# Will this change to a Trainium2 kernel pass its check?

The kernel runs 3 model parts in a row (ditxl, bertb, codegen350) on the 8 cores of one Trainium2 chip. It is written with Tile and Bass and kept as a source tree under src/, which a build step joins into one file. The check builds it, runs it in the instruction-level simulator with the race detector on, and compares the outputs with a reference. The source before the change passes.

## The change

~~~diff
--- a/src/bertb/config.py
+++ b/src/bertb/config.py
@@ -3,11 +3,12 @@
 AUG = 64
 SCALE = 0.125
 EPS = 1e-5
-HC = 24
+HC = 12
+V = 2 * HC
 def pair(rank):
     return rank if rank < 6 else rank - 6
 B_V, B_O, G_A, B_A, B_DOWN, G_M, B_M, B_Q, B_K = 0, 6, 12, 18, 24, 30, 36, 42, 44
-C_GA, C_BA, C_UP, C_DOWN, ROWS = 46, 54, 62, 66, 74
+C_GA, C_BA, C_UP, ROWS = 46, 54, 62, 66
 BROWS, WQKV, WO = 18, 20, 23
-WUP, WDN = (25, 26, 27, 28), (29, 30, 31, 32)
+WUP, WDN = (25, 26), (27, 28)
 
--- a/src/bertb/ff.py
+++ b/src/bertb/ff.py
@@ -1,9 +1,16 @@
+from src.common import exchange
 from src.common.kernel import ACT, ALU
 from src.common.norm_t import Norm, affine, center, copies, mean_pe, scaled, variance
 from src.common.stream import RING
 from src.bertb import config as c
-UP, DOWN, STATS = (4, 5, 6), (7, 0), (4, 5)
-PER = c.HC // 3
+UP, OWN, OTHER, STATS = (4, 5, 6), (0, 4), (7, 5), (6, 7)
+PER = c.V // 3
+FIRST = 4
+def exchange_pair(k):
+    t, s = k.t, k.s
+    exchange.to_pair(k, [
+        (t.b_x1p[:], t.b_x1[:], s.x_pair0, [(s.bo_dve, 12)]), (t.b_shp[:], t.b_sh[:], s.x_pair1, [(s.bs_dve, 1), (s.bu_act, 4)]),
+    ])
 def up(k):
     t, s, pe, act = k.t, k.s, k.pe, k.act
     pe.wait_ge(s.rows_u, 16)
@@ -12,19 +19,20 @@
         if q == 2:
             pe.wait_ge(s.bo_dve, 5)
         for i in range(PER):
-            m = PER * q + i
+            m = (PER * q + i) % c.HC
             pe.matmul(at(q, i), t.b_up[:], t.ident[: c.HC, m : m + 1].to_broadcast([c.HC, c.L]), start=i == 0, stop=False, skip_group_check=True)
+    for n in c.WUP:
+        pe.wait_ge(k.ring[n % RING], 16 * (n // RING + 1))
     for q in range(3):
         for i in range(PER):
-            m = PER * q + i
-            if m % 6 == 0:
-                n = c.WUP[m // 6]
-                w = (t.b_wup0, t.b_wup1, t.b_wup2, t.b_wup3)[m // 6]
-                pe.wait_ge(k.ring[n % RING], 16 * (n // RING + 1))
+            v = PER * q + i
+            m, x = v % c.HC, t.b_x1 if v < c.HC else t.b_x1p
+            if v == c.HC:
+                pe.wait_ge(s.x_pair0, exchange.RECV)
             for j in range(c.KC):
-                if m == 0:
+                if v == 0:
                     pe.wait_ge(s.bo_dve, 7 + j)
-                last = pe.matmul(at(q, i), w[:, j, 128 * (m % 6) : 128 * (m % 6) + 128], t.b_x1[:, j, :], start=False, stop=j == c.KC - 1, skip_group_check=True)
+                last = pe.matmul(at(q, i), t.b_wup[:, j, 128 * m : 128 * m + 128], x[:, j, :], start=False, stop=j == c.KC - 1, skip_group_check=True)
         last.then_inc(s.bu_pe, 1)
         act.wait_ge(s.bu_pe, q + 1)
         act.activation(t.b_hid[:, PER * q : PER * q + PER, :], k.bank(UP[q])[:, : PER * c.L].rearrange("p (m l) -> p m l", l=c.L), ACT.Gelu_apprx_tanh).then_inc(s.bu_act, 1)
@@ -32,31 +40,44 @@
     t, s, dve = k.t, k.s, k.dve
     dve.wait_ge(s.bo_dve, 12)
     dve.tensor_tensor(t.b_xb[:], t.b_x1[:], t.b_cols[:, c.B_DOWN : c.B_DOWN + 6].unsqueeze(2).to_broadcast([128, c.KC, c.L]), ALU.add).then_inc(s.bd_dve, 1)
+def products(k, banks, tokens, chunks, a):
+    t = k.t
+    for f in range(3):
+        out, at = k.bank(banks[a])[:, c.L * f : c.L * f + c.L], 128 * (3 * a + f)
+        for m in chunks:
+            last = k.pe.matmul(out, t.b_wdn[:, m, at : at + 128], t.b_hid[:, c.HC * tokens + m, :], start=m == 0 and f == 0, stop=m == c.HC - 1, skip_group_check=True)
+    return last
 def down(k):
-    t, s, pe, dve = k.t, k.s, k.pe, k.dve
-    for q in range(3):
-        pe.wait_ge(s.bu_act, q + 1)
-        if q == 0:
-            pe.wait_ge(s.up_act, 10)
-        for n in ((0, 1), (2,), (3,))[q]:
-            n = c.WDN[n]
-            pe.wait_ge(k.ring[n % RING], 16 * (n // RING + 1))
-        for f in range(c.KC):
-            out = k.bank(DOWN[f // 3])[:, c.L * (f % 3) : c.L * (f % 3) + c.L]
-            for j in range(PER * q, PER * q + PER):
-                w = (t.b_wdn0, t.b_wdn1, t.b_wdn2, t.b_wdn3)[j // 6]
-                last = pe.matmul(out, w[:, j % 6, 128 * f : 128 * f + 128], t.b_hid[:, j, :], start=j == 0 and f % 3 == 0, stop=j == c.HC - 1, skip_group_check=True)
-            if q == 2 and f % 3 == 2:
-                last.then_inc(s.bd_pe, 1)
+    t, s, pe, act, dve = k.t, k.s, k.pe, k.act, k.dve
+    half = lambda banks, a: k.bank(banks[a])[:, : 3 * c.L].rearrange("p (f l) -> p f l", l=c.L)
+    for n in c.WDN:
+        pe.wait_ge(k.ring[n % RING], 16 * (n // RING + 1))
+    pe.wait_ge(s.up_act, 10)
+    pe.wait_ge(s.bu_act, 1)
+    for a in range(2):
+        products(k, OWN, 0, range(FIRST), a)
+    pe.wait_ge(s.bu_act, 3)
+    for a in range(2):
+        products(k, OTHER, 1, range(c.HC), a).then_inc(s.bd_pe, 1)
+    dve.wait_ge(s.bd_pe, 1)
+    dve.tensor_copy(t.b_sh[:, :3, :], half(OTHER, 0)).then_inc(s.bs_dve, 1)
+    act.wait_ge(s.bd_pe, 2)
+    act.copy(t.b_sh[:, 3:, :], half(OTHER, 1)).then_inc(s.bu_act, 1)
+    for a in range(2):
+        products(k, OWN, 0, range(FIRST, c.HC), a).then_inc(s.bd_pe, 1)
     dve.wait_ge(s.bd_dve, 1)
-    for g in range(2):
-        dve.wait_ge(s.bd_pe, g + 1)
-        f = slice(3 * g, 3 * g + 3)
-        out = k.bank(DOWN[g])[:, : 3 * c.L].rearrange("p (f l) -> p f l", l=c.L)
-        dve.tensor_tensor(t.b_r[:, f, :], out, t.b_xb[:, f, :], ALU.add).then_inc(s.bd_dve, 1)
+    for a in range(2):
+        f = slice(3 * a, 3 * a + 3)
+        dve.wait_ge(s.bd_pe, 3 + a)
+        dve.tensor_tensor(t.b_r[:, f, :], half(OWN, a), t.b_xb[:, f, :], ALU.add).then_inc(s.bs_dve, 1)
+    dve.wait_ge(s.x_pair1, exchange.RECV)
+    for a in range(2):
+        f = slice(3 * a, 3 * a + 3)
+        dve.wait_ge(s.bs_dve, 2 + a)
+        dve.tensor_tensor(t.b_r[:, f, :], t.b_r[:, f, :], t.b_shp[:, f, :], ALU.add).then_inc(s.bd_dve, 1)
 def ln(k):
     t, s = k.t, k.s
-    return Norm(t.b_r[:], t.b_rb[:], t.b_c[:], t.b_sq[:], t.b_rstd[:], t.b_t[:], t.eps5[:], c.D, STATS, (s.bd_pe, s.bd_dve, s.bd_act), {"pe": 2, "dve": 1, "act": 0})
+    return Norm(t.b_r[:], t.b_rb[:], t.b_c[:], t.b_sq[:], t.b_rstd[:], t.b_t[:], t.eps5[:], c.D, STATS, (s.bd_pe, s.bd_dve, s.bd_act), {"pe": 4, "dve": 1, "act": 0})
 def ln_start(k):
     m = ln(k)
     copies(k, m, 2), mean_pe(k, m, 2), center(k, m, 2)
--- a/src/bertb/load.py
+++ b/src/bertb/load.py
@@ -1,13 +1,13 @@
 from src.common.stream import issue, issue_by_rank
 from src.bertb import config as c
-ROW_DMAS = 11
+ROW_DMAS = 10
 def rows(k):
     t, sp = k.t, k.sp
     sp.wait_ge(k.s.su_pool, 9)
     for at, name, n in (
         (c.B_V, "bertb_b_v", 6), (c.B_O, "bertb_b_o", 6), (c.G_A, "bertb_g_a", 6), (c.B_A, "bertb_b_a", 6), (c.B_DOWN, "bertb_b_down", 6),
         (c.G_M, "bertb_g_m", 6), (c.B_M, "bertb_b_m", 6), (c.C_GA, "codegen350_g_a", 8), (c.C_BA, "codegen350_b_a", 8),
-        (c.C_UP, "codegen350_b_up", 4), (c.C_DOWN, "codegen350_b_down", 8),
+        (c.C_UP, "codegen350_b_up", 4),
     ):
         sp.dma_start(t.b_rows[at : at + n, :], k.ins[name].rearrange("(n p) -> n p", p=128)).then_inc(k.s.rows_b, 16)
     sp.dma_start(t.b_up[:], k.ins["bertb_b_up"].rearrange("(n p) -> n p", p=128)).then_inc(k.s.rows_u, 16)
@@ -19,13 +19,11 @@
         return small + [(t.b_wqkv[:, i], g("w_" + n)[:, at].rearrange("(k p) n -> p k n", p=128)) for i, n in enumerate("qkv")]
     issue_by_rank(k, c.BROWS, 5, mine)
     issue(k, c.WO, [(t.b_wo[:], g("w_o").rearrange("(k p) n -> p k n", p=128))])
-def cut(k, i):
-    g = lambda n: k.ins["bertb_" + n].rearrange("(k p) n -> p k n", p=128)
-    t = k.t
-    up, dn = (t.b_wup0, t.b_wup1, t.b_wup2, t.b_wup3)[i], (t.b_wdn0, t.b_wdn1, t.b_wdn2, t.b_wdn3)[i]
-    return (up[:], g("w_up")[:, :, 768 * i : 768 * i + 768]), (dn[:], g("w_down")[:, 6 * i : 6 * i + 6, :])
-def up(k, i):
-    issue(k, c.WUP[i], [cut(k, i)[0]])
-def down(k, i):
-    issue(k, c.WDN[i], [cut(k, i)[1]])
+def ff(k, first, name, tile):
+    w, n = k.ins["bertb_" + name].rearrange("(k p) n -> p k n", p=128), tile.shape[1] // 2
+    issue(k, first, [(tile[:, n * i : n * i + n], w[:, n * i : n * i + n]) for i in range(2)])
+def up(k):
+    ff(k, c.WUP[0], "w_up", k.t.b_wup)
+def down(k):
+    ff(k, c.WDN[0], "w_down", k.t.b_wdn)
 
--- a/src/bertb/plan.py
+++ b/src/bertb/plan.py
@@ -1,24 +1,21 @@
 from concourse import mybir
 from src.common.arena import run
-from src.bertb.config import D, E, FF, HC, KC, L, NT, ROWS, T
+from src.bertb.config import D, E, HC, KC, L, NT, ROWS, T, V
 BF, F32 = mybir.dt.bfloat16, mybir.dt.float32
 def columns(at):
     return run(at, ("b_rows", [ROWS, 128], BF, "load", "qkv"), ("b_cols", [128, ROWS], F32, "qkv", "cout"), ("b_up", [HC, 128], BF, "load", "bup"))
-UP, DN = [128, KC, 768], [128, 6, D]
 def first(at):
     return run(
         at,
         ("b_wqkv", [128, 3, KC, 128], BF, "load", "bqkv"), ("b_wo", [128, KC, D], BF, "load", "boproj"), ("b_pT", [128, 2, NT, T], BF, "battn", "battn"),
-        ("b_wup0", UP, BF, "load", "bup"), ("b_wup1", UP, BF, "load", "bup"),
+        ("b_wup", [128, KC, 128 * HC], BF, "load", "bup"),
     )
 def ff(at):
-    return run(at, ("b_wup2", UP, BF, "oproj", "bup"), ("b_wup3", UP, BF, "oproj", "bup"), ("b_wdn0", DN, BF, "oproj", "bdn"))
-def over_round0(at):
-    return run(at, ("b_wdn3", DN, BF, "bqkv", "bdn"))
-def over_wo(at):
-    return run(at, ("b_wdn1", DN, BF, "upc", "bdn"), ("b_wdn2", DN, BF, "upc", "bdn"), ("b_out", [L, D], BF, "bout", "bout"))
+    return run(at, ("b_wdn", [128, HC, D], BF, "oproj", "bdn"))
+def rows(at):
+    return run(at, ("b_out", [L, D], BF, "bout", "bout"))
 def over_up(at):
-    return run(at, ("b_hid", [128, HC, L], BF, "bup", "bdn"))
+    return run(at, ("b_hid", [128, V, L], BF, "bup", "bdn"))
 def acts(at):
     ch = [128, KC, L]
     return run(
@@ -31,5 +28,6 @@
         ("b_xb", ch, F32, "bqkv", "bdn"), ("b_r", ch, F32, "boproj", "bdn"), ("b_rb", ch, BF, "boproj", "bdn"), ("b_c", ch, BF, "boproj", "bdn"),
         ("b_sq", ch, BF, "boproj", "bdn"), ("b_rstd", [128, L], F32, "boproj", "bdn"), ("b_t", ch, BF, "boproj", "bdn"),
         ("b_x1", ch, BF, "boproj", "bdn"), ("b_y", ch, BF, "bdn", "bout"),
+        ("b_x1p", ch, BF, "boproj", "bdn"), ("b_sh", ch, BF, "bdn", "bdn"), ("b_shp", ch, BF, "boproj", "bdn"),
     )
 
--- a/src/codegen350/config.py
+++ b/src/codegen350/config.py
@@ -5,5 +5,5 @@
 EPS = 1e-5
 PIECE = 24
 GROUP = 8
-KEYS = (34, 35, 24, 33)
+KEYS = (30, 31, 24, 29)
 
--- a/src/codegen350/plan.py
+++ b/src/codegen350/plan.py
@@ -15,14 +15,16 @@
     return run(at, (f"c_k{i}", CACHE, BF, first, "cattn"))
 def received(at):
     return run(at, ("c_ya", [128, 8, XC, 48], BF, "boproj", "cqkv"))
-def values(at, *pieces):
-    return run(at, *((f"c_v{i}", CACHE, BF, "bout", "cattn") for i in pieces))
+def values(at, first, *pieces):
+    return run(at, *((f"c_v{i}", CACHE, BF, first, "cattn") for i in pieces))
 def wo(at):
-    return run(at, ("c_wo", [128, 2, D], BF, "bout", "cout"))
+    return run(at, ("c_wo", [128, 2, D], BF, "battn", "cout"))
 def wqkv(at):
     return run(at, ("c_wqkv", [128, 3, KC, 128], BF, "bup", "cqkv"))
-def weights(at):
-    return run(at, ("c_wup", [128, KC, 512], BF, "bdn", "cattn"), ("c_wdn", [128, 4, D], BF, "bdn", "cout"))
+def wup(at):
+    return run(at, ("c_wup", [128, KC, 512], BF, "oproj", "cattn"))
+def wdn(at):
+    return run(at, ("c_wdn", [128, 4, D], BF, "bout", "cout"))
 def acts(at):
     f, x, h = "bdn", [128, XC, B], [128, B]
     return run(
--- a/src/common/exchange.py
+++ b/src/common/exchange.py
@@ -6,6 +6,16 @@
     k.pool.remote_dma_broadcast_einops(every, mine, sem, sent or k.s.sent, repeat=pattern)
 def scatter(k, every, mine, sem, pattern, sent=None):
     k.pool.remote_dma_broadcast_einops(every, mine, sem, sent or k.s.sent, rearrange=pattern)
+def to_pair(k, sends):
+    for arm in k.pool.switch_core_id(n=128):
+        there = logical_to_physical_core_id(arm.logical ^ 1)
+        mask = get_dma_mask_from_physical(logical_to_physical_core_id(arm.logical), there)
+        assert bin(mask).count("1") == RECV
+        peer = CoreAddress.from_physical(there)
+        for dst, src, sem, waits in sends:
+            for w, n in waits:
+                k.pool.wait_ge(w, n)
+            k.pool.remote_dma(dst, src, sem, k.s.sent_pair, peer.pnc, peer.rid, mask)
 def to_rank0(k, dst_of, src, sem, sent, own):
     for arm in k.pool.switch_core_id(n=128):
         rank = arm.logical % 8
--- a/src/common/sems.py
+++ b/src/common/sems.py
@@ -1,6 +1,6 @@
 from src.common.stream import NAMES as STREAM
 COMMON = (
-    "su_pool su_fix enda got0 end1 got1 end end2 late_q late_u late_f late_v sent sent_h2 sent_ff sent0 own0 sent1 "
+    "su_pool su_fix enda got0 end1 got1 end end2 late_q late_u late_f late_v sent sent_h2 sent_ff sent_pair sent0 own0 sent1 "
     "own1 sent2 own2 at_pe at_max at_row at_exp at_pv at_mix"
 ).split()
 DITXL = (
@@ -11,7 +11,7 @@
 ).split()
 BERTB = (
     "rows_b rows_u bc_pe bc_dve bf_dve x_hand0 x_hand1 bq_pe bq_act bq_dve x_bmix bo_pe bo_dve bo_act bu_pe bu_act "
-    "bd_pe bd_dve bd_act br_pe br_act x_y1_0"
+    "bd_pe bd_dve bd_act bs_dve br_pe br_act x_pair0 x_pair1 x_y1_0"
 ).split()
 CODEGEN350 = (
     "rows_c cr_pe cr_dve ck_pe ck_act ck_dve x_hand_c cl_pe cl_dve cl_act cq_pe cq_dve cq_act cs_pe cs_dve cs_act "
--- a/src/main.py
+++ b/src/main.py
@@ -16,6 +16,7 @@
         spec[layer + "_w_up"] = (None, ALL)
         spec[layer + "_b_up"] = (ALL,)
         spec[layer + "_w_down"] = (ALL, None)
+    spec["bertb_w_up"], spec["bertb_b_up"], spec["bertb_w_down"] = (None, "hbm"), ("hbm",), ("hbm", None)
     spec["codegen350_w_o"] = (ALL, None)
     spec["codegen350_k_past"] = (None, ALL, None, None)
     spec["codegen350_v_past"] = (None, ALL, None, None)
--- a/src/plan.py
+++ b/src/plan.py
@@ -14,31 +14,30 @@
 C_CONSTS, EARLY_AT = c.consts(at)
 EARLY, MIDDLE_AT = d.early(EARLY_AT)
 D_FF, b_ff_at = d.ff(EARLY_AT)
-B_FF, k0_at = b.ff(b_ff_at)
+B_FF, c_wup_at = b.ff(b_ff_at)
+C_WDN, _ = c.wdn(b_ff_at)
+C_WUP, k0_at = c.wup(c_wup_at)
 K0, k0_end = c.key(k0_at, 0, "oproj")
-B_ROUND0, round0_end = b.over_round0(EARLY_AT)
-C_RECEIVED, received_end = c.received(round0_end)
-C_WO, _ = c.wo(EARLY_AT)
-C_WEIGHTS, weights_end = c.weights(b_ff_at)
+V3, _ = c.values(EARLY_AT, "bqkv", 3)
+C_RECEIVED, received_end = c.received(EARLY_AT + 9216)
 MIDDLE, ROWS_AT = d.middle(MIDDLE_AT)
 ff_at = MIDDLE_AT + 20736
-B_OVER_WO, over_wo_end = b.over_wo(MIDDLE_AT)
-V012, _ = c.values(MIDDLE_AT, 0, 1, 2)
-V3, _ = c.values(b_ff_at + 18432, 3)
-C_VALUES = C_RECEIVED + V012 + V3 + C_WO
+V012, v_end = c.values(MIDDLE_AT, "upc", 0, 1, 2)
+B_ROWS, over_wo_end = b.rows(v_end)
 B_OVER_UP, k1_at = b.over_up(ff_at)
 K1, k1_end = c.key(k1_at, 1, "bup")
 ROWS, FIRST_AT = d.rows(ROWS_AT)
 B_ACTS, acts_end = b.acts(ROWS_AT)
+C_WO, _ = c.wo(ROWS_AT)
 B_FIRST, k2_at = b.first(FIRST_AT)
 C_WQKV, _ = c.wqkv(FIRST_AT)
 C_ACTS, c_acts_end = c.acts(FIRST_AT + 13824)
 K2, k3_at = c.key(k2_at, 2, "load")
 K3, end = c.key(k3_at, 3, "load")
-PLAN = CONST + D_COLS + B_COLS + C_CONSTS + EARLY + D_FF + B_FF + C_VALUES + C_WEIGHTS + MIDDLE + B_ROUND0 + B_OVER_WO + B_OVER_UP
-PLAN += C_WQKV + ROWS + B_ACTS + B_FIRST + C_ACTS + K0 + K1 + K2 + K3
+PLAN = CONST + D_COLS + B_COLS + C_CONSTS + EARLY + D_FF + B_FF + C_WDN + C_WUP + V3 + C_RECEIVED + MIDDLE + V012 + B_ROWS + B_OVER_UP
+PLAN += ROWS + B_ACTS + C_WO + B_FIRST + C_WQKV + C_ACTS + K0 + K1 + K2 + K3
 FREE = END - BASE - end
-assert received_end <= EARLY_AT + 2 * 6912 and k0_end <= MIDDLE_AT and weights_end <= k0_at and over_wo_end <= ff_at and k1_end <= ff_at + 10368
+assert received_end <= EARLY_AT + 2 * 6912 and k0_end <= MIDDLE_AT and over_wo_end <= ff_at and k1_end <= ff_at + 10368
 assert c_acts_end <= k2_at and acts_end <= FIRST_AT, (c_acts_end - k2_at, acts_end - FIRST_AT)
 assert FREE >= 0, FREE
 LOADED = {"late_f": {"c_wdn", "c_wo"}, "late_v": {"c_v0", "c_v1", "c_v2", "c_v3"}}
--- a/src/schedule.py
+++ b/src/schedule.py
@@ -73,7 +73,7 @@
     up.late(k, 3, 1, 0, 4)
     boproj.ln_start(k)
     up.late(k, 3, 1, 4)
-    boproj.ln_end(k)
+    boproj.ln_end(k), ff.exchange_pair(k)
     up.late(k, 4, 0)
     k.act.preload_act_table(ACT.Gelu_apprx_tanh)
     up.gelu(k, 1, 2, 3), up.gelu(k, 1, 3, 1), up.gelu(k, 1, 4, 0)
@@ -173,6 +173,7 @@
         k.sp.nop().then_inc(s.end2, 1)
         k.pool.wait_ge(s.sent, 10 * exchange.SENT)
         k.pool.wait_ge(s.sent_h2, 6 * exchange.SENT)
+        k.pool.wait_ge(s.sent_pair, 2 * exchange.SENT)
         k.pool.wait_ge(s.sent_ff, 6 * exchange.SENT)
     store((k.outs[2].rearrange("t (r f) -> t r f", r=8), t.c_y[:]))
 
--- a/src/stream_order.py
+++ b/src/stream_order.py
@@ -9,25 +9,19 @@
     b.first(k)
     b.rows(k)
     g.keys(k, 2)
-    b.up(k, 0), b.up(k, 1)
     g.rows(k)
     wait(s.x_mix0, RECV)
-    wait(s.at_pv, 2)
-    b.up(k, 2), b.up(k, 3)
-    wait(s.x_h2_02, RECV)
-    b.down(k, 0)
+    b.up(k)
     wait(s.x_hand1, RECV)
-    wait(s.op1_pe, 4)
-    b.down(k, 1), b.down(k, 2)
-    wait(s.rd_pe, 3)
-    b.down(k, 3), g.keys(k, 3)
+    b.down(k)
+    g.keys(k, 3)
     wait(s.x_bmix, RECV)
     g.keys(k, 0)
     wait(s.bo_pe, 3)
     g.qkv(k)
     wait(s.up_pe, 10)
     g.keys(k, 1)
-    wait(s.bd_pe, 2)
+    wait(s.op1_pe, 4)
     g.values(k, 0)
     wait(s.x_hand_c, RECV)
     g.ff(k, 0)
~~~

## Review

The change reworks the bertb feed-forward into pairs of cores and moves many tiles in src/plan.py. What order do the phases take in src/schedule.py, and where does bertb ff stand?

~~~text
$ cat -n src/schedule.py | sed -n '1,80p'
1	from concourse import mybir
2	from src.bertb import ff, qkv as bqkv
3	from src.bertb import heads as bheads
4	from src.bertb import oproj as boproj
5	from src.bertb import out as bout
6	from src.codegen350 import ff as cff
7	from src.codegen350 import keys, rot, scores
8	from src.codegen350 import qkv as cqkv
9	from src import stream_order as stream
10	from src.codegen350.load import COUNTS
11	from src.plan import FIRST, LOADED, SCORES, SECOND, SUM
12	from src.common import exchange, setup
13	from src.common.warm import warm
14	from src.ditxl import columns, down, heads, ln1, load, mod, oproj, out, own, qkv, up
15	BF, ACT = mybir.dt.bfloat16, mybir.ActivationFunctionType
16	def first_vectors(k):
17	    mod.silu(k)
18	    load.short_rows(k)
19	    columns.first_biases(k, 6)
20	    mod.first(k, 7)
21	    load.late_rows(k)
22	def start(k):
23	    k.act.preload_act_table_set("exp_and_others")
24	    setup.constants(k)
25	    load.early(k)
26	    qkv.fixed(k)
27	    mod.cond(k, 7)
28	    k.act.preload_act_table_set("natural_log_exp_and_others")
29	    ln1.ln1(k, lambda: first_vectors(k), lambda: mod.first_total(k, 7))
30	    mod.first_columns(k, 7)
31	    mod.apply_first(k)
32	def ditxl(k):
33	    heads.run(k)
34	    oproj.send_mix(k)
35	    mod.second_total(k, 4)
36	    own.own_rows(k, 4)
37	    bqkv.columns(k, 4)
38	    oproj.turn(k, 0), oproj.project(k, 0)
39	    oproj.turn(k, 1)
40	    oproj.ln2_start(k, 0)
41	    oproj.project(k, 1, 0, 1)
42	    oproj.ln2_end(k, 0), oproj.send_h2(k, 0)
43	    oproj.project(k, 1, 1)
44	    up.up(k, 0, 0, 2)
45	    oproj.ln2_start(k, 1)
46	    up.up(k, 0, 2)
47	    oproj.ln2_end(k, 1), oproj.send_h2(k, 1)
48	    k.act.preload_act_table(ACT.Gelu_apprx_tanh)
49	    up.up(k, 1), up.up(k, 2)
50	    bqkv.fixed(k)
51	    down.residual(k, 0)
52	    down.down(k, 0, 0, 3), down.send(k, 0, 0)
53	    down.down(k, 0, 3, 6), down.send(k, 0, 1)
54	    down.down(k, 0, 6, 7)
55	    down.total(k, 0, 0), bqkv.hand_over(k, 0)
56	    down.down(k, 0, 7, 8)
57	    down.total(k, 0, 1), bqkv.hand_over(k, 1)
58	    down.down(k, 0, 8, 9), down.send(k, 0, 2)
59	    rot.ranks(k), rot.masks(k), rot.rotation(k, 3)
60	    for m in range(2):
61	        up.late(k, m, m + 1), up.gelu(k, 1, m, m + 1)
62	    k.act.preload_act_table_set("natural_log_exp_and_others")
63	    k.pe.wait_ge(k.s.cr_dve, rot.COLUMNS)
64	def bertb(k):
65	    bqkv.products(k), bqkv.empty(k)
66	    bheads.run(k, lambda: (down.total(k, 0, 2), boproj.residual(k)), lambda: up.late(k, 2, 3, 0, 3), lambda: up.late(k, 2, 3, 3, 6), lambda: up.late(k, 2, 3, 6))
67	    boproj.send_mix(k, 8)
68	    k.pe.wait_ge(k.s.at_mix, 8)
69	    k.pe.wait_ge(k.s.up_act, 7)
70	    keys.turns(k, 0, (6, 7, 2))
71	    boproj.project(k)
72	    keys.turned(k, k.pe, 3)
73	    up.late(k, 3, 1, 0, 4)
74	    boproj.ln_start(k)
75	    up.late(k, 3, 1, 4)
76	    boproj.ln_end(k)
77	    up.late(k, 4, 0)
78	    k.act.preload_act_table(ACT.Gelu_apprx_tanh)
79	    up.gelu(k, 1, 2, 3), up.gelu(k, 1, 3, 1), up.gelu(k, 1, 4, 0)
80	    ff.up(k), ff.residual(k)
~~~

What does the second part of src/schedule.py schedule after the late up products, including bertb down and codegen350?

~~~text
$ cat -n src/schedule.py | sed -n '80,159p'
80	    ff.up(k), ff.residual(k)
81	    k.act.preload_act_table_set("natural_log_exp_and_others")
82	    ff.down(k)
83	    down.down(k, 1, 0, 1)
84	    ff.ln_start(k)
85	    down.down(k, 1, 1, 2)
86	    ff.ln_end(k), rot.zeros(k)
87	    cqkv.hand_over(k)
88	    k.pool.wait_ge(k.s.x_hand_c, exchange.RECV)
89	    down.down(k, 1, 2, 3), down.send(k, 1, 0)
90	    keys.turns(k, 3, (6, 7, 0))
91	    down.down(k, 1, 3, 5)
92	    k.pe.wait_ge(k.s.bd_act, 4)
93	    out.rows(k, 0)
94	    keys.turned(k, k.pe, 6)
95	    down.residual(k, 1)
96	def codegen350(k):
97	    cqkv.ln_start(k)
98	    down.down(k, 1, 5, 6), down.send(k, 1, 1)
99	    cqkv.ln_end(k)
100	    k.pe.wait_ge(k.s.cl_act, 2)
101	    k.pe.wait_ge(k.s.dn_dve, 15)
102	    keys.turns(k, 6, (6, 7, 2))
103	    k.pe.wait_ge(k.s.ro_act, 2)
104	    keys.turned(k, k.pe, 8)
105	    cqkv.products(k)
106	    keys.turns(k, 9, (5, 1, 3))
107	    keys.turned(k, k.pe, 9)
108	    down.down(k, 1, 6, 7)
109	    k.pe.wait_ge(k.s.cq_act, 2)
110	    bout.rows(k, 7)
111	    keys.turned(k, k.pe, 12)
112	    down.down(k, 1, 7, 9), down.send(k, 1, 2)
113	def codegen350_scores(k):
114	    k.act.preload_act_table(ACT.Gelu_apprx_tanh)
115	    k.pe.wait_ge(k.s.dn_dve, 17)
116	    cff.up(k, 0, 2)
117	    keys.turned(k, k.pe, 12)
118	    scores.scores(k)
119	    cff.up(k, 2, 4), cff.gelu(k)
120	    k.act.preload_act_table_set("natural_log_exp_and_others")
121	    k.pe.wait_ge(k.s.cq_dve, 4)
122	    for p in range(3):
123	        down.total(k, 1, p)
124	    out.rows(k, 1)
125	def codegen350_end(k):
126	    scores.maximum(k)
127	    scores.exps(k)
128	    cff.share_start(k)
129	    cff.share_down(k, 0)
130	    k.pe.wait_ge(k.s.ro_act, 4)
131	    scores.values(k)
132	    cff.share_down(k, 1)
133	    cff.share(k)
134	def program(k):
135	    tc, nc, s, t = k.tc, k.nc, k.s, k.t
136	    k.y0 = [nc.dram_tensor(f"y0_rows{u}", [384, 1152], BF) for u in range(2)]
137	    k.y1 = nc.dram_tensor("y1_rows", [384, 768], BF)
138	    def store(*pairs):
139	        for arm in tc.SwitchCoreId([mybir.EngineType.SP], n=128):
140	            if arm.logical % 8 == 0:
141	                for out, src in pairs:
142	                    nc.sync.dma_start(out, src)
143	    used = lambda names: [v[:] for n, v in vars(t).items() if n in names]
144	    first = {(s.enda, 1): used(FIRST) + [k.psum[:]], (s.got0, 1): [k.y0[0][:, :], k.y1[:, :]]}
145	    for n, tensors in LOADED.items():
146	        first[getattr(s, n), COUNTS[n]] = used(tensors)
147	    with tc.tile_critical(name="layers", done=first):
148	        stream.stream(k)
149	        start(k)
150	        ditxl(k)
151	        bertb(k)
152	        codegen350(k)
153	        k.dve.wait_ge(s.ck_act, 6)
154	        k.dve.wait_ge(s.cq_act, 2)
155	        k.dve.memset(t.c_nm[:], 0.0).then_inc(s.enda, 1)
156	        exchange.wait_rank0(k.sp, [s.x_y0_0], 1, s.sent0, s.own0)
157	        exchange.wait_rank0(k.sp, [s.x_y1_0], 1, s.sent1, s.own1)
158	        k.sp.nop().then_inc(s.got0, 1)
159	    store((k.outs[0][384:768, :], k.y0[0][:, :]), (k.outs[1][:, :], k.y1[:, :]))
~~~

The schedule lines showed ff.down at line 82, then down.down(1, 0, 1), ff.ln_start and out.rows behind bd_act 4. The hazards are shared PSUM banks 0 and 4 to 7, bytes of c_wdn, counts of bd_pe, bs_dve and bu_act, and gpsimd queue blocking. What does old src/bertb/ff.py do?

~~~text
$ cat -n src/bertb/ff.py | sed -n '1,65p'
1	from src.common.kernel import ACT, ALU
2	from src.common.norm_t import Norm, affine, center, copies, mean_pe, scaled, variance
3	from src.common.stream import RING
4	from src.bertb import config as c
5	UP, DOWN, STATS = (4, 5, 6), (7, 0), (4, 5)
6	PER = c.HC // 3
7	def up(k):
8	    t, s, pe, act = k.t, k.s, k.pe, k.act
9	    pe.wait_ge(s.rows_u, 16)
10	    at = lambda q, i: k.bank(UP[q])[:, c.L * i : c.L * i + c.L]
11	    for q in range(3):
12	        if q == 2:
13	            pe.wait_ge(s.bo_dve, 5)
14	        for i in range(PER):
15	            m = PER * q + i
16	            pe.matmul(at(q, i), t.b_up[:], t.ident[: c.HC, m : m + 1].to_broadcast([c.HC, c.L]), start=i == 0, stop=False, skip_group_check=True)
17	    for q in range(3):
18	        for i in range(PER):
19	            m = PER * q + i
20	            if m % 6 == 0:
21	                n = c.WUP[m // 6]
22	                w = (t.b_wup0, t.b_wup1, t.b_wup2, t.b_wup3)[m // 6]
23	                pe.wait_ge(k.ring[n % RING], 16 * (n // RING + 1))
24	            for j in range(c.KC):
25	                if m == 0:
26	                    pe.wait_ge(s.bo_dve, 7 + j)
27	                last = pe.matmul(at(q, i), w[:, j, 128 * (m % 6) : 128 * (m % 6) + 128], t.b_x1[:, j, :], start=False, stop=j == c.KC - 1, skip_group_check=True)
28	        last.then_inc(s.bu_pe, 1)
29	        act.wait_ge(s.bu_pe, q + 1)
30	        act.activation(t.b_hid[:, PER * q : PER * q + PER, :], k.bank(UP[q])[:, : PER * c.L].rearrange("p (m l) -> p m l", l=c.L), ACT.Gelu_apprx_tanh).then_inc(s.bu_act, 1)
31	def residual(k):
32	    t, s, dve = k.t, k.s, k.dve
33	    dve.wait_ge(s.bo_dve, 12)
34	    dve.tensor_tensor(t.b_xb[:], t.b_x1[:], t.b_cols[:, c.B_DOWN : c.B_DOWN + 6].unsqueeze(2).to_broadcast([128, c.KC, c.L]), ALU.add).then_inc(s.bd_dve, 1)
35	def down(k):
36	    t, s, pe, dve = k.t, k.s, k.pe, k.dve
37	    for q in range(3):
38	        pe.wait_ge(s.bu_act, q + 1)
39	        if q == 0:
40	            pe.wait_ge(s.up_act, 10)
41	        for n in ((0, 1), (2,), (3,))[q]:
42	            n = c.WDN[n]
43	            pe.wait_ge(k.ring[n % RING], 16 * (n // RING + 1))
44	        for f in range(c.KC):
45	            out = k.bank(DOWN[f // 3])[:, c.L * (f % 3) : c.L * (f % 3) + c.L]
46	            for j in range(PER * q, PER * q + PER):
47	                w = (t.b_wdn0, t.b_wdn1, t.b_wdn2, t.b_wdn3)[j // 6]
48	                last = pe.matmul(out, w[:, j % 6, 128 * f : 128 * f + 128], t.b_hid[:, j, :], start=j == 0 and f % 3 == 0, stop=j == c.HC - 1, skip_group_check=True)
49	            if q == 2 and f % 3 == 2:
50	                last.then_inc(s.bd_pe, 1)
51	    dve.wait_ge(s.bd_dve, 1)
52	    for g in range(2):
53	        dve.wait_ge(s.bd_pe, g + 1)
54	        f = slice(3 * g, 3 * g + 3)
55	        out = k.bank(DOWN[g])[:, : 3 * c.L].rearrange("p (f l) -> p f l", l=c.L)
56	        dve.tensor_tensor(t.b_r[:, f, :], out, t.b_xb[:, f, :], ALU.add).then_inc(s.bd_dve, 1)
57	def ln(k):
58	    t, s = k.t, k.s
59	    return Norm(t.b_r[:], t.b_rb[:], t.b_c[:], t.b_sq[:], t.b_rstd[:], t.b_t[:], t.eps5[:], c.D, STATS, (s.bd_pe, s.bd_dve, s.bd_act), {"pe": 2, "dve": 1, "act": 0})
60	def ln_start(k):
61	    m = ln(k)
62	    copies(k, m, 2), mean_pe(k, m, 2), center(k, m, 2)
63	def ln_end(k):
64	    m, t = ln(k), k.t
65	    variance(k, m, 2), scaled(k, m, 2), affine(k, m, 2, t.b_y[:], t.b_cols[:, c.G_M : c.G_M + 6], t.b_cols[:, c.B_M : c.B_M + 6])
~~~

The stream order decides when weights load over old tiles. What does src/stream_order.py wait for before each load?

~~~text
$ cat -n src/stream_order.py | sed -n '1,37p'
1	from src.bertb import load as b
2	from src.codegen350 import load as g
3	from src.common.exchange import RECV
4	from src.ditxl import load as d
5	def stream(k):
6	    s, wait = k.s, k.sp.wait_ge
7	    d.first(k)
8	    d.second(k)
9	    b.first(k)
10	    b.rows(k)
11	    g.keys(k, 2)
12	    b.up(k, 0), b.up(k, 1)
13	    g.rows(k)
14	    wait(s.x_mix0, RECV)
15	    wait(s.at_pv, 2)
16	    b.up(k, 2), b.up(k, 3)
17	    wait(s.x_h2_02, RECV)
18	    b.down(k, 0)
19	    wait(s.x_hand1, RECV)
20	    wait(s.op1_pe, 4)
21	    b.down(k, 1), b.down(k, 2)
22	    wait(s.rd_pe, 3)
23	    b.down(k, 3), g.keys(k, 3)
24	    wait(s.x_bmix, RECV)
25	    g.keys(k, 0)
26	    wait(s.bo_pe, 3)
27	    g.qkv(k)
28	    wait(s.up_pe, 10)
29	    g.keys(k, 1)
30	    wait(s.bd_pe, 2)
31	    g.values(k, 0)
32	    wait(s.x_hand_c, RECV)
33	    g.ff(k, 0)
34	    for i in range(1, 4):
35	        g.values(k, i)
36	    g.ff(k, 1), g.out(k)
37	    wait(s.late_v, 64)
~~~

The stream order names g.keys, g.qkv, g.values and g.ff. What does src/codegen350/load.py issue in each?

~~~text
$ grep -rnE . src/codegen350/load.py
1:from src.common.stream import issue
2:from src.codegen350 import config as c
3:def rows(k):
4:    t, sp, g = k.t, k.sp, lambda n: k.ins["codegen350_" + n]
5:    for dst, src in ((t.c_cs[:, 0, :], g("cos")[:, :]), (t.c_cs[:, 1, :], g("sin")[:, :]), (t.c_bdn[:], g("b_down").rearrange("(a d) -> a d", a=1))):
6:        sp.dma_start(dst, src).then_inc(k.s.rows_c, 16)
7:def piece(k, name, i, tile):
8:    src = k.ins["codegen350_" + name][c.PIECE * i : c.PIECE * (i + 1)]
9:    return tile[:], src.rearrange("b h (p two) e -> (h p) b (two e)", two=2)
10:def keys(k, i):
11:    issue(k, c.KEYS[i], [piece(k, "k_past", i, (k.t.c_k0, k.t.c_k1, k.t.c_k2, k.t.c_k3)[i])])
12:COUNTS = {"late_f": 48, "late_v": 64}
13:def qkv(k):
14:    for i, n in enumerate("qkv"):
15:        k.sp.dma_start(k.t.c_wqkv[:, i], k.ins["codegen350_w_" + n].rearrange("(k p) n -> p k n", p=128)).then_inc(k.s.late_q, 16)
16:def ff(k, i):
17:    dst, name = ((k.t.c_wup, "w_up"), (k.t.c_wdn, "w_down"))[i]
18:    k.sp.dma_start(dst[:], k.ins["codegen350_" + name].rearrange("(k p) n -> p k n", p=128)).then_inc((k.s.late_u, k.s.late_f)[i], 16)
19:def values(k, i):
20:    k.sp.dma_start(*piece(k, "v_past", i, (k.t.c_v0, k.t.c_v1, k.t.c_v2, k.t.c_v3)[i])).then_inc(k.s.late_v, 16)
21:def out(k):
22:    src = k.ins["codegen350_w_o"].rearrange("(h e) n -> e h n", h=2)
23:    for i in range(2):
24:        k.sp.dma_start(k.t.c_wo[64 * i : 64 * i + 64], src).then_inc(k.s.late_f, 16)
~~~

New STATS banks are 6 and 7, while src/schedule.py line 90 gives keys.turns banks 6, 7 and 0 with no wait shown. Which engines read the stats banks in src/common/norm_t.py, and with which counts?

~~~text
$ cat -n src/common/norm_t.py | sed -n '1,46p'
1	from src.common.kernel import ACT, ALU
2	class Norm:
3	    def __init__(self, r, rb, c, sq, rstd, t, eps, width, banks, sems, base, sums=None):
4	        self.r, self.rb, self.c, self.sq, self.rstd, self.t, self.eps, self.width = r, rb, c, sq, rstd, t, eps, width
5	        self.banks, self.pe, self.dve, self.act, self.base = banks, *sems, base
6	        self.chunks, self.tokens = r.shape[1], r.shape[2]
7	        self.sums = list(range(self.chunks)) if sums is None else sums
8	def copies(k, m, groups):
9	    n = m.chunks // groups
10	    for g in range(groups):
11	        k.act.wait_ge(m.dve, m.base["dve"] + g + 1)
12	        k.act.copy(m.rb[:, n * g : n * g + n, :], m.r[:, n * g : n * g + n, :]).then_inc(m.act, 1)
13	def mean_pe(k, m, groups):
14	    n = m.chunks // groups
15	    ps = k.bank(m.banks[0])[:, : m.tokens]
16	    for i, j in enumerate(m.sums):
17	        if i < m.chunks and i % n == 0:
18	            k.pe.wait_ge(m.act, m.base["act"] + i // n + 1)
19	        last = k.pe.matmul(ps, k.t.ones[:], m.rb[:, j, :], start=i == 0, stop=i == len(m.sums) - 1)
20	    last.then_inc(m.pe, 1)
21	def center(k, m, groups):
22	    shape = [128, m.chunks, m.tokens]
23	    ps = k.bank(m.banks[0])[:, : m.tokens].unsqueeze(1).to_broadcast(shape)
24	    k.dve.wait_ge(m.pe, m.base["pe"] + 1)
25	    k.dve.wait_ge(m.dve, m.base["dve"] + groups)
26	    k.dve.scalar_tensor_tensor(m.c, ps, 1.0 / m.width, m.r, ALU.mult, ALU.subtract, reverse1=True).then_inc(m.dve, 1)
27	    k.act.wait_ge(m.dve, m.base["dve"] + groups + 1)
28	    k.act.activation(m.sq, m.c, ACT.Square, scale=float(m.width) ** -0.5).then_inc(m.act, 1)
29	def variance(k, m, groups):
30	    ps = k.bank(m.banks[1])[:, : m.tokens]
31	    k.pe.wait_ge(m.act, m.base["act"] + groups + 1)
32	    for i, j in enumerate(m.sums):
33	        last = k.pe.matmul(ps, k.t.ones[:], m.sq[:, j, :], start=i == 0, stop=i == len(m.sums) - 1)
34	    last.then_inc(m.pe, 1)
35	    k.act.wait_ge(m.pe, m.base["pe"] + 2)
36	    k.act.activation(m.rstd, ps, ACT.Ln, bias=m.eps).then_inc(m.act, 1)
37	    k.act.wait_ge(m.act, m.base["act"] + groups + 2)
38	    k.act.activation(m.rstd, m.rstd, ACT.Exp, scale=-0.5).then_inc(m.act, 1)
39	def scaled(k, m, groups):
40	    k.dve.wait_ge(m.act, m.base["act"] + groups + 3)
41	    k.dve.tensor_mul(m.t, m.c, m.rstd.unsqueeze(1).to_broadcast([128, m.chunks, m.tokens])).then_inc(m.dve, 1)
42	def affine(k, m, groups, out, gain, bias, of=None):
43	    k.dve.wait_ge(m.dve, m.base["dve"] + groups + 2)
44	    for j in range(out.shape[1]):
45	        i = j if of is None else of[j]
46	        k.dve.tensor_scalar(out[:, j, :], m.t[:, i, :], gain[:, j : j + 1], bias[:, j : j + 1], ALU.mult, ALU.add).then_inc(m.dve, 1)
~~~

The norm lines show the scalar engine reading the second stats bank at Ln, counted bd_act 4. On the other side stands the key transposition on banks 6, 7 and 0. What does src/codegen350/keys.py wait for before writing a bank?

~~~text
$ cat -n src/codegen350/keys.py | sed -n '1,34p'
1	from src.common.kernel import BF
2	from src.common.stream import RING
3	from src.codegen350 import config as c
4	GROUPS = c.B // c.GROUP
5	def tile(k, b):
6	    t = k.t
7	    return (t.c_k0, t.c_k1, t.c_k2, t.c_k3)[b // c.PIECE], b % c.PIECE
8	def key_t(k, b):
9	    v, i = tile(k, b)
10	    return v[:, i, :]
11	ORDER = (6, 7, 8, 9, 10, 11, 0, 1, 2, 3, 4, 5)
12	def turn(k, r, bank):
13	    s, pe, engine = k.s, k.pe, (k.act, k.dve)[r % 2]
14	    first = c.GROUP * ORDER[r]
15	    v, i = tile(k, first)
16	    if i == 0:
17	        n = c.KEYS[first // c.PIECE]
18	        pe.wait_ge(k.ring[n % RING], 16 * (n // RING + 1))
19	    ps = k.bank(bank, dt=BF)
20	    for b in range(c.GROUP):
21	        last = pe.transpose(ps[:, 128 * b : 128 * b + 128], v[:, i + b, :], k.t.ident[:])
22	    last.then_inc(s.ck_pe, 1)
23	    engine.wait_ge(s.ck_pe, r + 1)
24	    out, src = v[:, i : i + c.GROUP, :], ps.rearrange("p (b n) -> p b n", n=128)
25	    if engine is k.act:
26	        engine.copy(out, src).then_inc(s.ck_act, 1)
27	    else:
28	        engine.tensor_copy(out, src).then_inc(s.ck_dve, 1)
29	def turns(k, first, banks):
30	    for i, bank in enumerate(banks):
31	        turn(k, first + i, bank)
32	def turned(k, engine, n):
33	    engine.wait_ge(k.s.ck_act, (n + 1) // 2)
34	    engine.wait_ge(k.s.ck_dve, n // 2)
~~~

Turn r=4 writes bank 7 from the tensor engine without a wait for Ln. Which banks, waits and sends does src/ditxl/down.py use for unit 1?

~~~text
$ cat -n src/ditxl/down.py | sed -n '1,53p'
1	from src.common import exchange
2	from src.common.kernel import ALU
3	from src.common.stream import RING
4	from src.ditxl import config as c
5	BANKS = ((0, 4, 5), (2, 3, 1))
6	SUM_BANKS = ((6, 7, 6), (1, 2, 1))
7	def down(k, u, first, last_chunk):
8	    t, s, pe, dve = k.t, k.s, k.pe, k.dve
9	    if first == 0:
10	        if u == 0:
11	            for i in (c.WDN, c.WDN + 1):
12	                pe.wait_ge(k.ring[i % RING], 16 * (i // RING + 1))
13	            pe.wait_ge(s.op1_act, 6)
14	        else:
15	            dve.wait_ge(s.sent_ff, 3 * exchange.SENT)
16	    for m in range(first, last_chunk):
17	        if m >= 3:
18	            pe.wait_ge(s.dn_dve, 9 * u + m - 2)
19	        ps = k.bank(BANKS[u][m % 3])[:, :384]
20	        for j, n in enumerate(c.CHUNKS):
21	            if m == 0:
22	                pe.wait_ge(s.up_act, 5 * u + j + 1)
23	            mm = pe.matmul(ps, t.d_wdn[:n, j, 128 * m : 128 * m + 128], t.d_hid[:n, j, :], start=j == 0, stop=j == 4)
24	        mm.then_inc(s.dn_pe, 1)
25	        dve.wait_ge(s.dn_pe, 9 * u + m + 1)
26	        dve.tensor_copy(t.d_part[:, :, m, :], ps.rearrange("p (s l) -> p s l", s=8)).then_inc(s.dn_dve, 1)
27	def send(k, u, p):
28	    t, s, f = k.t, k.s, slice(3 * p, 3 * p + 3)
29	    k.pool.wait_ge(s.dn_dve, 9 * u + 3 * p + 3)
30	    exchange.scatter(k, (t.d_pr0, t.d_pr1)[u][:, :, f, :], t.d_part[:, :, f, :], getattr(s, f"x_ff_{u}{p}"), "R p S m l -> S p R m l", s.sent_ff)
31	def residual(k, u):
32	    t, dve = k.t, k.dve
33	    dve.tensor_tensor(t.d_r[:, u], t.d_r[:, u], t.d_mbd[:].unsqueeze(2).to_broadcast([128, c.KC, c.L]), ALU.add).then_inc(k.s.rd_dve, 1)
34	def total(k, u, p):
35	    t, s, pe, dve = k.t, k.s, k.pe, k.dve
36	    ps = k.bank(SUM_BANKS[u][p])[:, : 3 * c.L]
37	    f = slice(3 * p, 3 * p + 3)
38	    pe.wait_ge(getattr(s, f"x_ff_{u}{p}"), exchange.RECV)
39	    if u == 0:
40	        pe.wait_ge(s.up_act, 5)
41	    else:
42	        pe.wait_ge(s.dn_dve, 18)
43	    if p == 2:
44	        pe.wait_ge(s.rd_dve, 10 * u + 4)
45	    for r in range(8):
46	        mm = pe.matmul(ps, t.ident[:], (t.d_pr0, t.d_pr1)[u][:, r, f, :], start=r == 0, stop=r == 7)
47	    mm.then_inc(s.rd_pe, 1)
48	    dve.wait_ge(s.rd_pe, 3 * u + p + 1)
49	    if p == 0:
50	        dve.wait_ge(s.rd_dve, 10 * u + 1)
51	    for m in range(3):
52	        j = 3 * p + m
53	        dve.scalar_tensor_tensor(t.d_y[:, u, j, :], ps[:, c.L * m : c.L * m + c.L], t.d_mod[:, 3, j : j + 1], t.d_r[:, u, j, :], ALU.mult, ALU.add).then_inc(s.rd_dve, 1)
~~~

The hand-over after ff.ln_end stands between the variance products and the turns on banks 6, 7 and 0. What do cqkv.hand_over and its neighbours in src/codegen350/qkv.py put on each engine?

~~~text
$ cat -n src/codegen350/qkv.py | sed -n '1,59p'
1	from src.common import exchange
2	from src.common.kernel import ALU
3	from src.common.norm_t import Norm, affine, center, mean_pe, scaled, variance
4	from src.codegen350 import config as c
5	BANKS = {"q": 4, "k": 6, "v": 7, "qr": 0, "kr": 6}
6	STATS = (6, 7)
7	def hand_over(k):
8	    k.pool.wait_ge(k.s.bd_dve, 11)
9	    exchange.gather(k, k.t.c_ya[:], k.t.b_y[:], k.s.x_hand_c, "R p k l -> S p R k l")
10	def ln(k):
11	    t, s = k.t, k.s
12	    base = {"pe": 0, "dve": 1, "act": -1}
13	    return Norm(t.c_x[:], t.c_x[:], t.c_c[:], t.c_sq[:], t.c_rstd[:], t.c_t[:], t.eps5[:], c.D, STATS, (s.cl_pe, s.cl_dve, s.cl_act), base, c.SUMS)
14	def ln_start(k):
15	    t, s, m = k.t, k.s, ln(k)
16	    k.dve.wait_ge(s.x_hand_c, exchange.RECV)
17	    for i in range(2):
18	        k.dve.tensor_copy(t.c_x[:, :, 48 * i : 48 * i + 48], t.c_ya[:, 6 + i, :, :]).then_inc(s.cl_dve, 1)
19	    k.pe.wait_ge(s.cl_dve, 2)
20	    mean_pe(k, m, 1), center(k, m, 1)
21	def ln_end(k):
22	    t, s, m = k.t, k.s, ln(k)
23	    variance(k, m, 1), scaled(k, m, 1)
24	    affine(k, m, 1, t.c_hT[:], t.b_cols[:, 46:54], t.b_cols[:, 54:62], [j % c.XC for j in range(c.KC)])
25	    k.dve.tensor_scalar(t.c_xm[:], t.c_x[:], t.c_first[:], None, ALU.mult).then_inc(s.cl_dve, 1)
26	def products(k):
27	    t, s, pe, dve, act = k.t, k.s, k.pe, k.dve, k.act
28	    for i, n in enumerate("qkv"):
29	        ps = k.bank(BANKS[n])[:, : c.B]
30	        if i == 0:
31	            pe.wait_ge(s.late_q, 48)
32	        for j in range(c.KC):
33	            if i == 0:
34	                pe.wait_ge(s.cl_dve, 5 + j)
35	            last = pe.matmul(ps, t.c_wqkv[:, i, j, :], t.c_hT[:, j, :], start=j == 0, stop=j == c.KC - 1)
36	        last.then_inc(s.cq_pe, 1)
37	    act.wait_ge(s.cq_pe, 3)
38	    for h in range(2):
39	        act.copy(t.c_v[:, h, :], k.bank(BANKS["v"])[64 * h : 64 * h + 64, : c.B]).then_inc(s.cq_act, 1)
40	    qr = k.bank(BANKS["qr"])[:, : 4 * c.B].rearrange("p (i b) -> p i b", i=4)
41	    kr = k.bank(BANKS["kr"])[:, : 2 * c.B].rearrange("p (h b) -> p h b", h=2)
42	    dve.wait_ge(s.cq_pe, 1)
43	    dve.tensor_copy(t.c_q[:], k.bank(BANKS["q"])[:, : c.B]).then_inc(s.cq_dve, 1)
44	    pe.wait_ge(s.cq_dve, 1)
45	    for i in range(4):
46	        last = pe.matmul(qr[:, i, :], t.c_rot4[:, i, :], t.c_q[:], start=True, stop=True)
47	    last.then_inc(s.cq_pe, 1)
48	    dve.wait_ge(s.cq_pe, 2)
49	    dve.tensor_copy(t.c_k[:], k.bank(BANKS["k"])[:, : c.B]).then_inc(s.cq_dve, 1)
50	    dve.wait_ge(s.cq_pe, 4)
51	    dve.tensor_copy(t.c_qbd[:], qr).then_inc(s.cq_dve, 1)
52	    pe.wait_ge(s.cq_dve, 2)
53	    for h in range(2):
54	        last = pe.matmul(kr[:, h, :], t.c_rot4[:, 2 * h, :], t.c_k[:], start=True, stop=True)
55	    last.then_inc(s.cq_pe, 1)
56	    dve.wait_ge(s.cq_pe, 5)
57	    dve.wait_ge(s.cq_dve, 3)
58	    own = t.c_qbd[:64].rearrange("p (h r) b -> p h r b", h=2)[:, :, 0, :]
59	    dve.tensor_mul(t.c_z[:], own, kr[:64]).then_inc(s.cq_dve, 1)
~~~

Another call between variance and the turns is rot.zeros in src/codegen350/rot.py. Which engine does it use, and what does it wait for?

~~~text
$ cat -n src/codegen350/rot.py | sed -n '1,45p'
1	from src.common.kernel import ALU
2	def ranks(k):
3	    t, s, dve = k.t, k.s, k.dve
4	    for arm in dve.switch_core_id(n=128):
5	        one = 1.0 if arm.logical % 8 == 0 else 0.0
6	        dve.memset(t.c_first[:], one).then_inc(s.cr_dve, 1)
7	        dve.memset(t.c_fr[:], one).then_inc(s.cr_dve, 1)
8	def masks(k):
9	    t, s, dve = k.t, k.s, k.dve
10	    for out, value in (
11	        (t.c_rot4[:], 0.0), (t.c_row[:, 0, :], 1.0), (t.c_row[:, 1, :], 0.0), (t.c_one[:], 1.0), (t.c_hrow[:, 0, 0:64], 1.0), (t.c_hrow[:, 1, 64:128], 1.0),
12	        (t.c_hrow[:, 0, 64:128], 0.0), (t.c_hrow[:, 1, 0:64], 0.0),
13	    ):
14	        dve.memset(out, value).then_inc(s.cr_dve, 1)
15	def rotation(k, bank):
16	    t, s, dve, pe = k.t, k.s, k.dve, k.pe
17	    dve.wait_ge(s.rows_c, 48)
18	    dve.wait_ge(s.cr_dve, 10)
19	    for h in range(2):
20	        for odd in range(2):
21	            at = slice(64 * h + odd, 64 * h + 32, 2)
22	            dve.tensor_copy(t.c_row[:, 0, at], t.c_cs[:, 0, :]).then_inc(s.cr_dve, 1)
23	            dve.tensor_scalar(t.c_row[:, 1, at], t.c_cs[:, 1, :], -1.0 if odd else 1.0, None, ALU.mult).then_inc(s.cr_dve, 1)
24	    pe.wait_ge(s.cr_dve, 18)
25	    ps = k.bank(bank)[:, 0:2]
26	    for i in range(2):
27	        last = pe.matmul(ps[:, i : i + 1], t.c_row[:, i, :], t.c_one[:], start=True, stop=True)
28	    last.then_inc(s.cr_pe, 1)
29	    pairs = t.ident[:].rearrange("p (a two) -> p a two", two=2)
30	    dve.wait_ge(s.cr_pe, 1)
31	    dve.tensor_copy(t.c_csc[:], ps).then_inc(s.cr_dve, 1)
32	    dve.tensor_copy(t.c_swap[:, :, 0], pairs[:, :, 1]).then_inc(s.cr_dve, 1)
33	    dve.tensor_copy(t.c_swap[:, :, 1], pairs[:, :, 0]).then_inc(s.cr_dve, 1)
34	    dve.wait_ge(s.cr_dve, 21)
35	    dve.tensor_scalar(t.c_swap[:], t.c_swap[:], t.c_csc[:, 1:2], None, ALU.mult).then_inc(s.cr_dve, 1)
36	    dve.wait_ge(s.cr_dve, 22)
37	    swapped = t.c_swap[:].rearrange("p a two -> p (a two)")
38	    dve.scalar_tensor_tensor(t.c_rot[:], t.ident[:], t.c_csc[:, 0:1], swapped, ALU.mult, ALU.add).then_inc(s.cr_dve, 1)
39	    dve.wait_ge(s.cr_dve, 23)
40	    for i in range(4):
41	        h, r = i // 2, i % 2
42	        dve.tensor_copy(t.c_rot4[:, i, 64 * r : 64 * r + 64], t.c_rot[:, 64 * h : 64 * h + 64]).then_inc(s.cr_dve, 1)
43	def zeros(k):
44	    k.dve.memset(k.t.c_p[:], 0.0).then_inc(k.s.cr_dve, 1)
45	COLUMNS, ROT = 19, 27
~~~

There is no tensor-engine wait between variance and turn r=4 that covers the read by Ln. Does the check report the race on PSUM bank 7?

## Verdict

1. The change halves the bertb hidden width per core, exchanges b_x1 and b_sh within a pair, and moves STATS of ff.py from banks (4, 5) to (6, 7).
2. Counts: the own additions count on bs_dve, the final ones raise bd_dve to 2 and 3, base pe is 4; norm_t.py lines 11, 24 and 35 fit.
3. Memory: b_wdn follows x_hand1, c_wdn follows x_hand_c and bd_dve 11 (codegen350/qkv.py line 8).
4. Queue: gpsimd waits for bs_dve 1 and bu_act 4, which need, besides the w_down loads and up_act 10, the earlier b_x1 send; no cycle found.
5. Main risk: variance writes bank 7 and the scalar engine reads it with Ln (norm_t.py line 36), counted bd_act 4. schedule.py line 90 then runs keys.turns(k, 3, (6, 7, 0)); turn r=4 makes the tensor engine write bank 7. keys.py line 18 waits only for a load, at r=3. down.down(k, 1, 2, 3) adds no tensor-engine wait. The wait for bd_act 4 stands at line 92, after the turns. Before, STATS were banks 4 and 5, so the turns met no such reader.
6. Nothing orders Ln's read with that write: data race. Bank 6 is closed by bd_act 3, bank 0 by the copies.

Forecast: data race.

## The check

~~~text
tile_stack_ditxl_bertb_codegen350.py: 43 modules, 1892 lines
E   concourse.bass_interp.WorkerRaceCondition: Worker process crashed during simulation: 1 (exit code 1), 2 (exit code 1), 3 (exit code 1), 4 (exit code 1), 5 (exit code 1), 6 (exit code 1), 7 (exit code 1), 8 (exit code 1)
E   Worker 1 raised bass_rust.PsumBankConflict: PSUM bank conflict (core 0): PE WRITE(banks) and the earlier Activation READ(banks) both use PSUM bank 7, partitions 0-31, and nothing orders them: the earlier instruction is Activation instruction #90 and engine PE is only synchronized with Activation instructions through #89. Two engines may not access one 2048-byte PSUM bank within the same 32-partition quadrant at the same time, reads included and whether or not their bytes overlap (here partitions 0-127 on Activation and 0-127 on PE): the bank is one single-ported RAM per partition and the hardware does not arbitrate. On trn2 the NEFF runs to completion and NRT reports TRAINIUM_NC_ERROR_TYPE_PSUM_COLLISION (NRT_EXEC_COMPLETED_WITH_ERR, code 1004), a colliding read can return corrupted data and a colliding Activation or DVE write is mostly dropped; measured for every pairing of a PE write, an Activation read or write and a DVE read or write in one block, clean across quadrants and across banks. Order the two with a semaphore wait, or put them on different banks. (neuron-cc's schedul
E   Prior Instruction I-4788 : ACT Activation wait:S[bd_pe]>=6 out=[dt.float32@timed_kernel/b_rstd_205_set:[[48, 128], [1, 48]]] in=[dt.float32@banks_set+3584:[[4096, 128], [1, 48]], dt.float32@timed_kernel/eps5_98_set:[[1, 128], [1, 1]], 1, 0] func=ActivationFunctionType.Ln  update:S[bd_act]++1 layer=timed_kernel
E   Current Instruction I-4824 :  PE Matmult out=[dt.bfloat16@banks_set+7168:[[8192, 128], [1, 128]]] in=[dt.bfloat16@timed_kernel/ident_94_set:[[128, 128], [1, 128]], dt.bfloat16@timed_kernel/c_k3_247_set+1024:[[3072, 128], [1, 128]]] start_tensor_calc=True stop_tensor_calc=True is_transpose=True tile_size=(128, 128) tile_position=(0, 0)  layer=timed_kernel
E   Prior READ AP: PhysicalAccessPattern(ap=[[4096, 128], [1, 48]], offset=3584, dtype=dt.float32, dynamic_ap_info=None, memref='banks', memsetref='banks_set', shape_register=None, bass_ap=None)
E   Current WRITE AP: PhysicalAccessPattern(ap=[[8192, 128], [1, 128]], offset=7168, dtype=dt.bfloat16, dynamic_ap_info=None, memref='banks', memsetref='banks_set', shape_register=None, bass_ap=None)
E   Prior Instruction Traceback:
E     File "test_sim_stack_ditxl_bertb_codegen350.py", line 1161, in test_tile_stack_ditxl_bertb_codegen350
E       _rtest()
E     File "test_sim_stack_ditxl_bertb_codegen350.py", line 867, in test_tile_stack_ditxl_bertb_codegen350
E       _ret = tile_stack_ditxl_bertb_codegen350_kernel(tc, ins, outs)
E     File "src/main.py:28, in tile_stack_ditxl_bertb_codegen350_kernel
E       schedule__program(k)
E     File "src/schedule.py:151, in schedule__program
E       schedule__bertb(k)
E     File "src/schedule.py:86, in schedule__bertb
E       bertb_ff__ln_end(k), codegen350_rot__zeros(k)
E     File "src/bertb/ff.py:86, in bertb_ff__ln_end
E       common_norm_t__variance(k, m, 2), common_norm_t__scaled(k, m, 2), common_norm_t__affine(k, m, 2, t.b_y[:], t.b_cols[:, bertb_config__G_M : bertb_config__G_M + 6], t.b_cols[:, bertb_config__B_M : bertb_config__B_M + 6])
E     File "src/common/norm_t.py:36, in common_norm_t__variance
E       k.act.activation(m.rstd, ps, common_kernel__ACT.Ln, bias=m.eps).then_inc(m.act, 1)
E   Current Instruction Traceback:
E     File "test_sim_stack_ditxl_bertb_codegen350.py", line 1161, in test_tile_stack_ditxl_bertb_codegen350
E       _rtest()
E     File "test_sim_stack_ditxl_bertb_codegen350.py", line 867, in test_tile_stack_ditxl_bertb_codegen350
E       _ret = tile_stack_ditxl_bertb_codegen350_kernel(tc, ins, outs)
E     File "src/main.py:28, in tile_stack_ditxl_bertb_codegen350_kernel
E       schedule__program(k)
E     File "src/schedule.py:151, in schedule__program
E       schedule__bertb(k)
E     File "src/schedule.py:90, in schedule__bertb
E       codegen350_keys__turns(k, 3, (6, 7, 0))
E     File "src/codegen350/keys.py:31, in codegen350_keys__turns
E       codegen350_keys__turn(k, first + i, bank)
E     File "src/codegen350/keys.py:21, in codegen350_keys__turn
E       last = pe.transpose(ps[:, 128 * b : 128 * b + 128], v[:, i + b, :], k.t.ident[:])
E   (The other workers' errors are in this exception's `raised`, and on stderr.)
1 failed
~~~

## Finding the cause

The check reported the PSUM conflict on bank 7 between Ln at norm_t.py line 36 and the transpose at keys.py line 21, as the trace said. Which banks does out.rows in src/ditxl/out.py take at schedule.py line 93, so that the wait for bd_act 4 may stand before the turns and still cover it?

~~~text
$ cat -n src/ditxl/out.py | sed -n '1,16p'
1	from src.common import exchange
2	from src.common.kernel import BF
3	from src.ditxl import config as c
4	BANKS = ((4, 5), (1, 2))
5	def rows(k, u):
6	    t, s, pe, act = k.t, k.s, k.pe, k.act
7	    pe.wait_ge(s.rd_dve, 10 * u + 10)
8	    for i, (b, f0, n) in enumerate(((BANKS[u][0], 0, 5), (BANKS[u][1], 5, 4))):
9	        ps = k.bank(b, dt=BF)[: c.L, :]
10	        for f in range(n):
11	            last = pe.transpose(ps[:, 128 * f : 128 * f + 128], t.d_y[:, u, f0 + f, :], t.ident[:])
12	        last.then_inc(s.ro_pe, 1)
13	        act.wait_ge(s.ro_pe, 2 * u + i + 1)
14	        act.copy(t.d_out[:, u, 128 * f0 : 128 * (f0 + n)], ps[:, : 128 * n]).then_inc(s.ro_act, 1)
15	    k.pool.wait_ge(s.ro_act, 2 * u + 2)
16	    exchange.to_rank0(k, lambda r: k.y0[u][c.L * r : c.L * (r + 1), :], t.d_out[:, u, :], *((s.x_y0_0, s.sent0, s.own0), (s.x_y0_1, s.sent2, s.own2))[u])
~~~

What does src/schedule.py hold between ff.down and out.rows?

~~~text
$ cat -n src/schedule.py | sed -n '80,112p'
80	    ff.up(k), ff.residual(k)
81	    k.act.preload_act_table_set("natural_log_exp_and_others")
82	    ff.down(k)
83	    down.down(k, 1, 0, 1)
84	    ff.ln_start(k)
85	    down.down(k, 1, 1, 2)
86	    ff.ln_end(k), rot.zeros(k)
87	    cqkv.hand_over(k)
88	    k.pool.wait_ge(k.s.x_hand_c, exchange.RECV)
89	    down.down(k, 1, 2, 3), down.send(k, 1, 0)
90	    keys.turns(k, 3, (6, 7, 0))
91	    down.down(k, 1, 3, 5)
92	    k.pe.wait_ge(k.s.bd_act, 4)
93	    out.rows(k, 0)
94	    keys.turned(k, k.pe, 6)
95	    down.residual(k, 1)
96	def codegen350(k):
97	    cqkv.ln_start(k)
98	    down.down(k, 1, 5, 6), down.send(k, 1, 1)
99	    cqkv.ln_end(k)
100	    k.pe.wait_ge(k.s.cl_act, 2)
101	    k.pe.wait_ge(k.s.dn_dve, 15)
102	    keys.turns(k, 6, (6, 7, 2))
103	    k.pe.wait_ge(k.s.ro_act, 2)
104	    keys.turned(k, k.pe, 8)
105	    cqkv.products(k)
106	    keys.turns(k, 9, (5, 1, 3))
107	    keys.turned(k, k.pe, 9)
108	    down.down(k, 1, 6, 7)
109	    k.pe.wait_ge(k.s.cq_act, 2)
110	    bout.rows(k, 7)
111	    keys.turned(k, k.pe, 12)
112	    down.down(k, 1, 7, 9), down.send(k, 1, 2)
~~~

ditxl/out.py takes banks 4 and 5 for unit 0, and schedule.py holds the wait for bd_act 4 at line 92, two lines after the turns that need it. A wait that stands earlier on the tensor engine still holds at line 93. Does the check pass once that wait precedes keys.turns?

The message names a PSUM bank conflict on bank 7: the scalar engine's Ln (norm_t.py line 36, on core 0, instruction 90 of that engine) reads the bank, and the tensor engine's transpose (keys.py line 21) writes it while knowing that engine only through instruction 89. The change set STATS in src/bertb/ff.py to (6, 7) instead of (4, 5), so variance puts its sum in bank 7, next in line for keys.turns(k, 3, (6, 7, 0)) at schedule.py line 90. Ln counts bd_act 4. The tensor engine waits for that count only at schedule.py line 92, after the turns, a place that was right for out.rows on banks 4 and 5. Placed before the turns, the wait would order the two.

~~~diff
--- a/src/schedule.py
+++ b/src/schedule.py
@@ -87,9 +87,9 @@
     cqkv.hand_over(k)
     k.pool.wait_ge(k.s.x_hand_c, exchange.RECV)
     down.down(k, 1, 2, 3), down.send(k, 1, 0)
+    k.pe.wait_ge(k.s.bd_act, 4)
     keys.turns(k, 3, (6, 7, 0))
     down.down(k, 1, 3, 5)
-    k.pe.wait_ge(k.s.bd_act, 4)
     out.rows(k, 0)
     keys.turned(k, k.pe, 6)
     down.residual(k, 1)
~~~

The conflict on bank 7 should go away, because Ln is complete before any transpose of the turns, and out.rows on banks 4 and 5 stays covered by the same wait. The check likely passes; no cycle is expected, since Ln needs only the variance products issued earlier.

~~~text
tile_stack_ditxl_bertb_codegen350.py: 43 modules, 1892 lines
Relative error of output 0 in the simulator: 2.491e-03
Relative error of output 1 in the simulator: 5.730e-03
Relative error of output 2 in the simulator: 7.382e-03
1 passed
~~~

The fix was run again with one part left out at a time (lines of the changed kernel):
- src/schedule.py:90: needed; without it: E   concourse.bass_interp.WorkerRaceCondition: Worker process crashed during simulation: 1 (exit code 1), 2 (exit code 1), 3 (exit code 1), 4 (exit code 1), 5 (exit code 1), 6 (exit code 1), 7 (exit c
- src/schedule.py:92: not needed, the check passes without it.

What is left of the fix, which passes:

~~~diff
--- a/src/schedule.py
+++ b/src/schedule.py
@@ -87,6 +87,7 @@
     cqkv.hand_over(k)
     k.pool.wait_ge(k.s.x_hand_c, exchange.RECV)
     down.down(k, 1, 2, 3), down.send(k, 1, 0)
+    k.pe.wait_ge(k.s.bd_act, 4)
     keys.turns(k, 3, (6, 7, 0))
     down.down(k, 1, 3, 5)
     k.pe.wait_ge(k.s.bd_act, 4)
~~~

## Why

The change set STATS in src/bertb/ff.py from banks (4, 5) to (6, 7), so the scalar engine's Ln (src/common/norm_t.py line 36) reads PSUM bank 7 and counts bd_act 4. At src/schedule.py line 90, keys.turns(k, 3, (6, 7, 0)) makes the tensor engine transpose into bank 7, while its wait for bd_act 4 stood at line 92. The check reported a PsumBankConflict between the two. With that wait ahead of the turns the check passed, with or without the later one; with neither, it ended in a WorkerRaceCondition whose cut-off line names no pair. In the source before the change and in both versions that passed, the tensor engine's wait for bd_act 4 preceded its next write to the bank Ln had read; in the change as first checked, it followed.

Read before the verdict: src/schedule.py:1-80, src/schedule.py:80-159, src/bertb/ff.py:1-65, src/stream_order.py:1-37, src/common/norm_t.py:1-46, src/codegen350/keys.py:1-34, src/ditxl/down.py:1-53, src/codegen350/qkv.py:1-59, src/codegen350/rot.py:1-45.
